# Will this change to a Trainium2 kernel pass its check?

The kernel runs 3 model parts in a row (pythia, phi, minicpm) on the 8 cores of one Trainium2 chip. It is written with Tile and Bass and kept as a source tree under src/, which a build step joins into one file. The check builds it, runs it in the instruction-level simulator with the race detector on, and compares the outputs with a reference. The source before the change passes.

## The change

~~~diff
--- a/src/common/stream.py
+++ b/src/common/stream.py
@@ -1,5 +1,5 @@
 from src.common.order import hold
-RING = 12
+RING = 8
 class Load:
     def __init__(self, tiles, *pieces, row=None):
         self.tiles, self.pieces, self.row = tiles if isinstance(tiles, list) else [tiles], pieces, row
--- a/src/minicpm/loads.py
+++ b/src/minicpm/loads.py
@@ -43,7 +43,6 @@
     k.stream.run("absorbed", loads, after, FLIGHT)
 def load_main(k, after):
     k.stream.run("main", k.wg.loads(k.ins["w_gate"], k.ins["w_up"]), after)
-    k.stream.flush(late=True)
 def _down(k, tiles, first):
     src = k.ins["w_down"][0 : KT_F * P, :].rearrange("(p t) n -> p t n", p=P)
     return [Load(tile_, (tile_[:], src[:, t : t + 1])) for t, tile_ in enumerate(tiles, first)]
@@ -53,6 +52,7 @@
     k.wd = Sliced(WD_CUTS, [*k.wd_late, *k.wd_early])
     rest = Load(k.wdr, (k.wdr[:], k.ins["w_down"][KT_F * P :, :]))
     k.stream.run("w_down", [rest, *_down(k, k.wd_late[:1], 0)], after)
+    k.stream.flush(late=True)
 def load_down_rest(k, after):
     k.stream.run("w_down_rest", _down(k, k.wd_late[1:], 1), after)
 
--- a/src/minicpm/plan.py
+++ b/src/minicpm/plan.py
@@ -14,7 +14,7 @@
 )
 IDLE = dict(
     latents=(0, 1), queries=(4, 2), received=(2, 1), keys_2a=(6, 1), keys_2b=(4, 1),
-    keys_3a=(6, 1), tail=(3, 1), context=(2, 1), before_fetch=(5, 4), mix=(2, 8), x2=(0, 10), activation=(2, 4),
+    keys_3a=(6, 1), tail=(3, 1), context=(2, 1), before_fetch=(5, 4), mix=(2, 8), x2=(0, 8), activation=(2, 4),
     hid=(2, 1), shares=(0, 6),
 )
 def plan():
--- a/src/phi/weave.py
+++ b/src/phi/weave.py
@@ -75,8 +75,10 @@
     down_first(k, 0, 6, range(3, 5))
     down_first(k, 6, JT - 2)
     down_last(k, JT - 2)
-def out(k, following):
+def out(k, following, prepare):
     k.part.append(k.part_last)
-    down_rest(k, *range(CHUNKS - 1))
+    down_rest(k, 0)
+    prepare()
+    down_rest(k, *range(1, CHUNKS - 1))
     return finish_first(k, following)
 
--- a/src/schedule.py
+++ b/src/schedule.py
@@ -50,8 +50,8 @@
         phi_weave.down(phi, lambda: minicpm_weave.repeat_angles(minicpm))
         settled = phi.exchange.settle()
         stage("phi.out", minicpm_loads.load_absorbed, minicpm, settled)
-        stage("minicpm.head", minicpm_weave.prepare, minicpm)
-        arrived = phi_weave.out(phi, minicpm)
+        prepare = lambda: minicpm_weave.prepare(minicpm)
+        arrived = stage("minicpm.head", phi_weave.out, phi, minicpm, prepare)
         fill = phi_down.last_chunk(phi)
         minicpm_weave.head(minicpm, phi, fill)
         stage("minicpm.query", minicpm_loads.load_down_early, minicpm, arrived)
~~~

## Review

The diff shrinks RING in src/common/stream.py from 12 to 8, moves flush(late=True) from load_main into the w_down load, and moves prepare into phi_weave.out. This look reads src/common/stream.py from the first hunk: what does RING bound, and what does flush with late set do to the stores that are held?

~~~text
$ cat -n src/common/stream.py | sed -n '1,75p'
1	from src.common.order import hold
2	RING = 12
3	class Load:
4	    def __init__(self, tiles, *pieces, row=None):
5	        self.tiles, self.pieces, self.row = tiles if isinstance(tiles, list) else [tiles], pieces, row
6	class Stream:
7	    def __init__(self, tc):
8	        self.tc, self.nc, self.turn, self.stores, self.late = tc, tc.nc, 0, [], []
9	        self.sems = [tc.alloc_semaphore(f"bulk{n}") for n in range(RING)]
10	        self.row_sems = [tc.alloc_semaphore(f"rows{n}") for n in range(2)]
11	        self.ranks = {}
12	    def run(self, name, loads, after=None, flight=RING):
13	        sp, done, counts = self.nc.sync, {}, [0] * RING
14	        begun = self.turn
15	        with self.tc.tile_critical(name=name, done=done):
16	            if after is not None:
17	                hold(self.tc, self.tc.active_crit_inst, after, "stream gate")
18	            for load in loads:
19	                n, before = self.turn % RING, (self.turn - flight) % RING
20	                if self.turn - flight >= begun:
21	                    sp.wait_ge(self.sems[before], counts[before])
22	                for out, in_ in load.pieces:
23	                    sp.dma_start(out=out, in_=in_, max_dma_last_dim=load.row).then_inc(self.sems[n], 16)
24	                counts[n] += 16 * len(load.pieces)
25	                done.setdefault((self.sems[n], counts[n]), []).extend(load.tiles)
26	                self.turn += 1
27	        self.flush()
28	    def flush(self, late=False, after=None):
29	        for out, in_ in [*self.stores, *(self.late if late else [])]:
30	            store = self.store_now(self.nc.sync, out, in_)
31	            if after is not None:
32	                hold(self.tc, store.ins, after, "store gate")
33	        self.stores, self.late = [], [] if late else self.late
34	    def piece(self, out, in_, engine=None):
35	        return (engine or self.nc.sync).dma_start(out=out, in_=in_)
36	    def rows(self, name, tiles, pieces):
37	        sem = self.row_sems[0]
38	        self.row_sems.reverse()
39	        with self.tc.tile_critical(name=name, done={(sem, 16 * len(pieces)): tiles}):
40	            for out, in_ in pieces:
41	                self.nc.scalar.dma_start(out=out, in_=in_).then_inc(sem, 16)
42	    def rank(self, engine):
43	        if id(engine) not in self.ranks:
44	            self.ranks[id(engine)] = engine.partition_id()
45	        return self.ranks[id(engine)]
46	    def store(self, out, in_, late=False):
47	        (self.late if late else self.stores).append((out, in_))
48	    def store_now(self, engine, out, in_):
49	        return engine.dma_start(out=out, in_=in_, cond=self.rank(engine) == 0)
~~~

RING sets the number of bulk semaphores and the default flight (lines 9 and 12); a load waits for counts[before] at line 21; flush issues late stores on nc.sync at lines 29-30. The second hunk is in src/minicpm/loads.py: what flight do its runs pass?

~~~text
$ cat -n src/minicpm/loads.py | sed -n '1,65p'
1	from src.common.base import P
2	from src.common.stream import Load
3	from src.common.transpose import as_row, load_columns
4	from src.common.weights import Sliced, model_slices
5	from src.minicpm.config import BL, C, KT_F, ROW_COS, ROW_GC, ROW_SIN, WD_CUTS, WD_EARLY, WQ_CUTS
6	FLIGHT = 4
7	def load_small(k):
8	    load_columns(k, k.gat, "g_a")
9	    rows = k.rows
10	    k.stream.rows("angles", [rows], [
11	        (rows[:, ROW_COS : ROW_COS + 16], k.ins["cos"][:, :]), (rows[:, ROW_SIN : ROW_SIN + 16], k.ins["sin"][:, :]),
12	        (rows[:, ROW_GC : ROW_GC + C], as_row(k.ins["g_c"])),
13	    ])
14	def load_g_m(k):
15	    load_columns(k, k.gmt, "g_m")
16	def _cut(tile_, out, src, pieces):
17	    n = out.shape[1] // pieces
18	    return [Load(tile_, (out[:, a : a + n], src[:, a : a + n])) for a in range(0, n * pieces, n)]
19	def _latents(k, i):
20	    src = k.ins["lat_past"].rearrange("b (p t) c -> b p (t c)", p=P)[i]
21	    return Load(k.lat[i], (k.lat[i][:].rearrange("p t c -> p (t c)"), src))
22	def _rot(k, pair):
23	    src = k.ins["rot_past"][2 * pair : 2 * pair + 2].rearrange("b (p t) r -> (b p) (t r)", t=32)
24	    return Load(k.rot[pair], (k.rot[pair][:].rearrange("p t r -> p (t r)"), src))
25	def load_front(k):
26	    columns = lambda t, n: t[:, 0 : n * 480].rearrange("p (t n) -> p t n", t=n)
27	    w_q = [
28	        Load(t, (columns(t, b - a), model_slices(k.ins["w_q"], a, b)))
29	        for t, (a, b) in zip(k.wq, WQ_CUTS.cuts)
30	    ]
31	    w_uk = Load(k.wuk, (k.wuk[:], k.ins["w_uk"].rearrange("(p k) h e -> p k (h e)", p=P)))
32	    w_kv = Load(k.wkv, (k.wkv[:], model_slices(k.ins["w_kv"], 0, 20)))
33	    k.stream.run("front", [w_q[0], w_uk, w_kv, *w_q[1:]])
34	def load_cache(k):
35	    k.stream.run("cache", [_rot(k, 0), _latents(k, 0), _latents(k, 1), _rot(k, 1), _latents(k, 2)])
36	def load_absorbed(k, after):
37	    latents = k.ins["lat_past"].rearrange("b (p t) c -> b p (t c)", p=P)[BL - 1]
38	    w_uv = k.ins["w_uv"].rearrange("(p k) h e -> p (k h e)", p=P)
39	    w_o = k.ins["w_o"].rearrange("(j q c) n -> q j (c n)", j=4, c=5)
40	    loads = _cut(k.lat[BL - 1], k.lat[BL - 1][:].rearrange("p t c -> p (t c)"), latents, 4)
41	    loads += _cut(k.wuv, k.wuv[:].rearrange("p k h e -> p (k h e)"), w_uv, 5)
42	    loads += [Load(k.wo, (k.wo[:, j].rearrange("p c n -> p (c n)"), w_o[:, j])) for j in range(4)]
43	    k.stream.run("absorbed", loads, after, FLIGHT)
44	def load_main(k, after):
45	    k.stream.run("main", k.wg.loads(k.ins["w_gate"], k.ins["w_up"]), after)
46	    k.stream.flush(late=True)
47	def _down(k, tiles, first):
48	    src = k.ins["w_down"][0 : KT_F * P, :].rearrange("(p t) n -> p t n", p=P)
49	    return [Load(tile_, (tile_[:], src[:, t : t + 1])) for t, tile_ in enumerate(tiles, first)]
50	def load_down_early(k, after):
51	    k.stream.run("w_down_early", _down(k, k.wd_early, KT_F - WD_EARLY), after)
52	def load_down(k, after):
53	    k.wd = Sliced(WD_CUTS, [*k.wd_late, *k.wd_early])
54	    rest = Load(k.wdr, (k.wdr[:], k.ins["w_down"][KT_F * P :, :]))
55	    k.stream.run("w_down", [rest, *_down(k, k.wd_late[:1], 0)], after)
56	def load_down_rest(k, after):
57	    k.stream.run("w_down_rest", _down(k, k.wd_late[1:], 1), after)
~~~

FLIGHT is 4 and load_absorbed passes it at line 43; every other run printed in that file takes the default; load_main ends at line 46 with the late flush. From the moved flush and from IDLE in the plan hunk: which lines put stores in the late list, which call flush, and where are IDLE keys and load_main, load_down used?

~~~text
$ grep -rnE 'late=|\.flush\(|\.late\b|IDLE|idle\(|load_main|load_down|stream\.run|stream\.store|store_now|settle\(|prepare|FLIGHT|RING' src
src/pythia/down.py:42:    k.exchange.settle()
src/pythia/down.py:44:    k.exchange.settle()
src/pythia/down.py:45:    k.stream.flush(late=True)
src/pythia/plan.py:36:    live("down", "phi.up", recvs_late=[[P, N_CORES, NL]] * 2, xres_late=[[P, NL]] * 2)
src/pythia/loads.py:18:    k.stream.run(f"wqkv{first}", loads[first:last])
src/pythia/loads.py:21:    k.stream.run("wup", [bias_load(k), bias, *k.wup.loads(k.ins["w_up"])])
src/pythia/loads.py:24:    k.stream.run("wdown", wo_loads(k) + w_down)
src/schedule.py:49:        phi.stream.flush(late=True)
src/schedule.py:51:        settled = phi.exchange.settle()
src/schedule.py:53:        stage("minicpm.head", minicpm_weave.prepare, minicpm)
src/schedule.py:57:        stage("minicpm.query", minicpm_loads.load_down_early, minicpm, arrived)
src/schedule.py:65:        phi.stream.flush(late=True)
src/common/handover.py:45:    k.stream.store(out_rows(k, i)[:, 0:NL], y[:], late=True)
src/common/handover.py:46:    k.stream.store(out_rows(k, i)[:, NL:], landing[:, NL:], late=True)
src/common/handover.py:51:        k.stream.store_now(engine, k.out[:, columns], landing[:, columns])
src/common/layer.py:16:        self.stream.flush(late=True)
src/common/stream.py:2:RING = 12
src/common/stream.py:8:        self.tc, self.nc, self.turn, self.stores, self.late = tc, tc.nc, 0, [], []
src/common/stream.py:9:        self.sems = [tc.alloc_semaphore(f"bulk{n}") for n in range(RING)]
src/common/stream.py:12:    def run(self, name, loads, after=None, flight=RING):
src/common/stream.py:13:        sp, done, counts = self.nc.sync, {}, [0] * RING
src/common/stream.py:19:                n, before = self.turn % RING, (self.turn - flight) % RING
src/common/stream.py:27:        self.flush()
src/common/stream.py:28:    def flush(self, late=False, after=None):
src/common/stream.py:29:        for out, in_ in [*self.stores, *(self.late if late else [])]:
src/common/stream.py:30:            store = self.store_now(self.nc.sync, out, in_)
src/common/stream.py:33:        self.stores, self.late = [], [] if late else self.late
src/common/stream.py:46:    def store(self, out, in_, late=False):
src/common/stream.py:47:        (self.late if late else self.stores).append((out, in_))
src/common/stream.py:48:    def store_now(self, engine, out, in_):
src/common/exchange.py:30:            self.settle()
src/common/exchange.py:32:    def settle(self):
src/phi/down.py:52:    k.exchange.settle()
src/phi/weave.py:8:from src.phi.loads import load_down, load_qkv, load_wo
src/phi/weave.py:18:    load_down(k)
src/phi/loads.py:7:    k.stream.run("phi_up", [*k.wup.loads(k.ins["w_up"]), bias_load(k)])
src/phi/loads.py:16:    k.stream.run("phi_qkv", loads + k.wv.loads(k.ins["w_v"]))
src/phi/loads.py:20:def load_down(k):
src/phi/loads.py:21:    k.stream.run("phi_down", _down(k, k.wdown_first, 0))
src/phi/loads.py:24:    k.stream.run("phi_wo", _down(k, k.wdown_last, len(k.wdown_first)) + wo_loads(k))
(77 lines in all)
~~~

Late stores come from src/common/handover.py lines 45-46; the list was cut at 40 of 77 lines, so the IDLE users and the minicpm callers were not shown. Line 49 and line 65 of src/schedule.py also flush late. This look, from the hunk in src/schedule.py: in what order do the stages run around phi_weave.out and prepare?

~~~text
$ cat -n src/schedule.py | sed -n '14,80p'
14	STAGES = (
15	    "pythia.head", "pythia.pass_two", "pythia.attend", "pythia.up", "pythia.down", "pythia.sums",
16	    "phi.head", "phi.up", "phi.qk", "phi.v", "phi.down", "phi.out",
17	    "minicpm.head", "minicpm.query", "minicpm.keys", "minicpm.attention", "minicpm.mix", "minicpm.ffn",
18	)
19	def run(arena, pythia, phi, minicpm):
20	    def stage(name, trace, *args):
21	        arena.enter(name)
22	        return trace(*args)
23	    stage("pythia.head", pythia_head.head, pythia)
24	    stage("pythia.pass_two", pythia_weave.pass_two, pythia)
25	    stage("pythia.attend", pythia_weave.attend, pythia)
26	    stage("pythia.up", pythia_up.up, pythia)
27	    stage("pythia.down", pythia_loads.load_residual, pythia, phi)
28	    phi_loads.load_up(phi)
29	    handed = len(phi.xg)
30	    pythia_down.down(pythia, range(0, 3))
31	    with block(pythia, pythia_down.traffic(pythia, phi), alternate=True):
32	        stage("pythia.sums", pythia_down.sums, pythia, phi)
33	        pythia_down.hand_on(pythia, phi)
34	        pythia_down.down(pythia, range(3, 4))
35	        phi_norm.gains(phi)
36	        phi.xres = pythia.y
37	        pythia_down.last_sum(pythia)
38	        stage("phi.head", phi_weave.head, phi)
39	    stage("phi.up", phi_weave.up, phi, lambda: pythia_down.late_sums(pythia, handed))
40	    arena.enter("phi.qk")
41	    late = pythia_down.late_traffic(pythia, handed)
42	    with block(phi, phi_down.traffic(phi, minicpm), late, minicpm_queries.traffic(minicpm)):
43	        pythia_down.late_collects(pythia, handed)
44	        phi_weave.qk(phi)
45	        stage("phi.v", minicpm_loads.load_small, minicpm)
46	        minicpm_loads.load_front(minicpm)
47	        phi_weave.v(phi)
48	        stage("phi.down", minicpm_loads.load_cache, minicpm)
49	        phi.stream.flush(late=True)
50	        phi_weave.down(phi, lambda: minicpm_weave.repeat_angles(minicpm))
51	        settled = phi.exchange.settle()
52	        stage("phi.out", minicpm_loads.load_absorbed, minicpm, settled)
53	        stage("minicpm.head", minicpm_weave.prepare, minicpm)
54	        arrived = phi_weave.out(phi, minicpm)
55	        fill = phi_down.last_chunk(phi)
56	        minicpm_weave.head(minicpm, phi, fill)
57	        stage("minicpm.query", minicpm_loads.load_down_early, minicpm, arrived)
58	        minicpm_weave.query(minicpm, fill)
59	        phi_down.send_rest(phi)
60	        stage("minicpm.keys", minicpm_weave.keys, minicpm)
61	        stage("minicpm.attention", minicpm_weave.attention, minicpm)
62	        stage("minicpm.mix", minicpm_weave.mix, minicpm)
63	        minicpm_weave.mixed(minicpm)
64	        phi_down.finish_rest(phi)
65	        phi.stream.flush(late=True)
66	        stage("minicpm.ffn", minicpm_weave.ffn, minicpm)
~~~

src/schedule.py enters phi.out and then minicpm.head, and phi_weave.out ran at line 54 after minicpm.head was already entered, so entry precedes out before and after the change. Prepare ran before out and would now run inside it. From the prepare lines in the src/schedule.py hunk: what does minicpm_weave.prepare take, and where does load_main stand?

~~~text
$ cat -n src/minicpm/weave.py | sed -n '1,80p'
1	from src.common.base import BF16, KD, P
2	from src.common.matmul import warm
3	from src.minicpm.attention import (
4	    context, exponentiate, negated_max, new_context, normalize_context, rope_scores, scores, softmax_sums,
5	    spread_reciprocals, weights,
6	)
7	from src.minicpm.consts import constants, late_constants, new_latent_constants, repeat_angles, rope_constants
8	from src.minicpm.ffn import (
9	    apply_g_m, clear_gate_slots, down, gate_up, gated_activation, hid_transposes, load_silu_table, residual,
10	    rms_of_x2, send_out, send_shares, square_x2, sum_of_squares, sum_shares,
11	)
12	from src.minicpm.keys import early_latents, latents, rot_evacuations, rot_transposes
13	from src.minicpm.latent import new_latent, new_latent_columns, new_latent_rows, new_latent_values, new_scores
14	from src.minicpm.loads import load_down, load_down_rest, load_g_m, load_main
15	from src.minicpm.mix import apply_w_o, apply_w_uv, open_w_o, send_mix, send_x2, transpose_mix, transpose_x2
16	from src.minicpm.plan import AT, IDLE
17	from src.minicpm.queries import (
18	    absorb_w_uk, project_new_latent, project_queries, queries_to_sbuf, receive_queries, rms_of_x, rms_to_columns,
19	    send_new_latent, send_queries, transpose_w_uk, transpose_x,
20	)
21	def idle(k, where, **how):
22	    bank, count = IDLE[where]
23	    return warm(k, k.ps[bank][:], count, **how)
24	def banks(k, *numbers):
25	    k.ps |= {n: k.bank("ps", [P, 512]) for n in numbers}
26	    k.ps16 |= {n: k.ps[n][:].bitcast(BF16) for n in numbers}
27	def prepare(k):
28	    banks(k, 2, 3, 4, 5, 6, 7)
29	    constants(k)
30	    k.nc.scalar.preload_act_table_set("natural_log_exp_and_others")
31	    rope_constants(k)
32	    transpose_w_uk(k)
33	    new_latent_constants(k)
34	def head(k, phi, fill):
35	    transpose_x(k)
36	    fill(2)
37	    rms_of_x(k, phi.recv_first[0 : k.x.shape[0]].rearrange("p c n -> p (c n)"))
38	def query(k, fill):
39	    project_queries(k, range(0, 10))
40	    project_new_latent(k)
41	    send_new_latent(k)
42	    project_queries(k, range(10, KD))
43	    rms_to_columns(k)
44	    queries_to_sbuf(k)
45	    fill(2)
46	    k.queries_ready = absorb_w_uk(k)
47	    send_queries(k)
48	    fill(2)
49	    rot_transposes(k, 0)
50	    fill(2)
51	    rot_evacuations(k, 0, "va")
52	    fill()
53	def keys(k):
54	    load_main(k, k.queries_ready)
55	    banks(k, 0, 1)
56	    k.kt = {}
57	    load_g_m(k)
58	    late_constants(k)
59	    early_latents(k, 0)
60	    new_latent_rows(k)
61	    idle(k, "latents")
62	    early_latents(k, 1)
63	    rot_transposes(k, 1)
64	    idle(k, "queries")
65	    new_latent(k)
66	def attention(k):
67	    k.kt[2], k.kt[3] = k.fresh("kt"), k.fresh("kt")
68	    receive_queries(k)
69	    idle(k, "received")
70	    rot_evacuations(k, 1, "aa")
71	    new_latent_values(k)
72	    rope_scores(k, 0, range(4))
73	    scores(k, 0, 0)
74	    scores(k, 0, 1)
75	    new_latent_columns(k)
76	    latents(k, 2, 0, "aa")
77	    idle(k, "keys_2a")
78	    scores(k, 0, 2)
79	    new_scores(k)
80	    scores(k, 0, 3)
~~~

prepare takes banks 2 to 7 at line 28 and then calls constants at line 29 and transpose_w_uk at line 32; keys takes banks 0 and 1 after load_main at line 54. Does down_rest take new banks after the prepare call? This follows from the src/phi/weave.py hunk.

~~~text
$ cat -n src/phi/down.py | sed -n '1,75p'
1	from src.common.base import ALU, CHUNKS, P
2	from src.common.exchange import Traffic
3	from src.common.handover import collect, hand_over, landings
4	from src.common.heads import JT, output_products, output_steps
5	from src.common.matmul import Woven
6	from src.common.partials import chunk, chunk_banks, chunk_pipeline, evacuate, in_place, scatter, sum_up
7	from src.common.pipeline import Step, pipeline
8	from src.common.transpose import copy
9	from src.phi.config import NT
10	def traffic(k, following):
11	    k.recv = [k.recv_first, k.recv_last]
12	    slots = ("sum0", "sum1", "x", "out0", "out1")
13	    return Traffic(slots, [*k.recv, *landings(k, range(NT)), following.x])
14	def _hid(k, tt):
15	    return lambda j: k.hid[:, j, tt * P : (tt + 1) * P]
16	def down_first(k, j0, j1, chunks=range(CHUNKS)):
17	    for j in range(j0, j1):
18	        for c in chunks:
19	            k.pe.matmul(k.acc0[c][:], _hid(k, 0)(j), chunk(k.wdown[j][:], c), start=j == 0, stop=False)
20	def down_last(k, j0):
21	    steps = [
22	        Step(
23	            lambda c=c: output_products(k, k.acc0[c][:], 0, c, _hid(k, 0), features=range(j0, JT), first=False),
24	            [(engine, lambda c=c, letter=letter: evacuate(k, letter, k.part[0], c, k.acc0[c]))],
25	        )
26	        for c, (engine, letter) in enumerate(((k.dve, "v"), (k.act, "a")) * CHUNKS) if c < CHUNKS
27	    ]
28	    done = [k.hid, k.mixT, k.mixR, *k.wo, *k.wdown[j0:]]
29	    pipeline(k, "phi_down0", steps, CHUNKS, emptied=[k.part[0], *k.acc0], filled=done)
30	    scatter(k, "sum0", k.recv[0], k.part[0])
31	def down_rest(k, *chunks):
32	    products = lambda n, ps: output_products(k, ps, 1, chunks[n], _hid(k, 1))
33	    parts, done = [(k.part[1], c) for c in chunks], [k.hid, k.mixT, k.mixR, *k.wo, *k.wdown]
34	    chunk_pipeline(k, f"phi_down{chunks[0] + 1}", min(2, len(chunks)), parts, products, filled=done)
35	def last_chunk(k):
36	    c, bank = CHUNKS - 1, chunk_banks(k, 1)[0]
37	    steps = output_steps(k, bank[:], 1, c, _hid(k, 1))
38	    return Woven(lambda step: step(), [(step,) for step in [*steps, lambda: evacuate(k, "a", k.part[1], c, bank)]])
39	def send_rest(k):
40	    scatter(k, "sum1", k.recv[1], k.part[1])
41	    collect(k, 0)
42	def residual(k):
43	    for x, rest in zip(k.xres, (k.rest_first, k.rest_last)):
44	        k.pool.tensor_tensor(out=rest[:], in0=x[:], in1=k.bsum[:], op=ALU.add)
45	def finish_first(k, following):
46	    sum_up(k, 0, k.rest_first[:])
47	    rows = k.y[0][0 : following.x.shape[0], :]
48	    arrival = hand_over(k, "x", following.x, rows)
49	    copy(k, "v", following.xs[:], rows)
50	    return arrival
51	def finish_rest(k):
52	    k.exchange.settle()
53	    sum_up(k, 1, k.rest_last[:], places=in_place(k.recv[1]))
54	    collect(k, 1)
~~~

down_rest calls chunk_pipeline (src/common/partials.py) with min(2, len(chunks)) at line 34, and last_chunk takes chunk_banks(k, 1) at line 36. With down_rest(k, 0) alone and then range(1, CHUNKS - 1) after prepare, how many banks does chunk_pipeline take, under which tag, and in which turn against banks 2 to 7?

~~~text
$ cat -n src/common/partials.py | sed -n '1,50p'
1	from src.common.base import ALU, CHUNKS, CW, F32, N_CORES, P
2	from src.common.pipeline import Step, pipeline
3	from src.common.transpose import copy
4	def chunk(w, c):
5	    return w.rearrange("p (r c n) -> p c r n", r=N_CORES, c=CHUNKS)[:, c]
6	def chunk_banks(k, count):
7	    return [k.bank("chunk", [P, N_CORES, CW]) for _ in range(count)]
8	def evacuate(k, engine, part, c, ps):
9	    return copy(k, engine, part[:, :, c * CW : (c + 1) * CW], ps[:])
10	def chunk_pipeline(k, name, depth, chunks, products, **done):
11	    tiles, steps = chunk_banks(k, depth), []
12	    for n, (part, c) in enumerate(chunks):
13	        ps = tiles[n % depth]
14	        frees = [part] * all(part is not other for other, _ in chunks[n + 1 :])
15	        frees += [ps] * (n + depth >= len(chunks))
16	        empty = lambda part=part, c=c, ps=ps: evacuate(k, "a", part, c, ps)
17	        steps.append(Step(lambda n=n, ps=ps: products(n, ps[:]), [(k.act, empty)], frees))
18	    pipeline(k, name, steps, depth, **done)
19	def scatter(k, slot, recv, part):
20	    k.exchange.send(slot, (recv[:], part[:]), rearrange="R p S n -> S p R n")
21	    k.exchange.arrive(slot, recv)
22	def in_place(recv):
23	    pairs = recv[:, 4:8].rearrange("p c n -> p (c n)").bitcast(F32).rearrange("p (c n) -> p c n", c=2)
24	    return recv[:, 0:4], pairs, pairs[:, 0]
25	def sum_up(k, i, *terms, engine=None, places=None):
26	    recv, (four, two, one) = k.recv[i], places or (k.four[:], k.two[:], k.one[:])
27	    add = lambda out, a, b: (engine or k.dve).tensor_tensor(out=out, in0=a, in1=b, op=ALU.add)
28	    k.exchange.arrivals_only(add(four, recv[:, 0:4], recv[:, 4:8]))
29	    add(two, four[:, 0:2], four[:, 2:4])
30	    add(one, two[:, 0], two[:, 1])
31	    for term in terms[:-1]:
32	        add(one, one, term)
33	    add(k.y[i][:], one, terms[-1])
~~~

chunk_pipeline takes depth banks under the name chunk (lines 7 and 11), so the split likely takes one bank before prepare and two after it; the turn against banks 2 to 7 was not shown. From k.bank at line 7 of src/common/partials.py: where is bank defined, which pool does it draw from with how many slots, how many chunks are there, and which phi and minicpm lines take banks?

~~~text
$ grep -rnE '\.bank\(|def bank|banks\(|psum|PSUM|bufs=|^CHUNKS|CHUNKS.*= [0-9]|chunk_pipeline\(|"(ps|chunk)"|acc0|x2=|"x2"|load_main\(|load_down\(k' src
src/pythia/down.py:13:    chunk_pipeline(
src/pythia/norm.py:6:    ps = k.bank("gains", [P, KD, 4])
src/pythia/norm.py:37:    ps = k.bank("turned", [P, t1 - t0, len(tiles) * P], BF16)
src/pythia/weave.py:9:    qkv_banks(k, 2)
src/pythia/weave.py:39:    qkv_banks(k, 3)
src/pythia/head.py:48:    idle = k.bank("warm", [P, T])[:]
src/pythia/head.py:65:    qkv_banks(k, 0)
src/pythia/head.py:80:    qkv_banks(k, 1)
src/pythia/plan.py:8:    live.banks(warm=[3], gains=[6], trig=[2], qkv=[0, 1, 2, 3, 4, 5, 0, 1])
src/pythia/plan.py:9:    live.banks(turned=[4, 5, 6, 7, 4, 5, 6, 7, 4, 5, 6, 7, 6, 7, 6])
src/pythia/plan.py:10:    live.banks(turned_heads=[0, 1, 5, 6], scores=[2], probs=[3], values=[7], mix=[6], bup=[4])
src/pythia/plan.py:11:    live.banks(up=[4, 5, 0, 1], chunk=[0, 1, 2, 3, 2, 3, 0, 1])
src/pythia/plan.py:31:    live.banks(owned=[4, 5, 6, 7])
src/pythia/up.py:8:    ps = k.bank("bup", [P, JT], BF16)
src/pythia/up.py:12:    k.up[f] = k.bank("up", [P, T])
src/pythia/attention.py:13:    sc = k.bank("scores", [P, T])
src/pythia/attention.py:21:    ps = k.bank("probs", [P, NT, P], BF16)
src/pythia/attention.py:27:        k.av[i] = k.bank("values", [P, HL, E + 1])
src/pythia/qkv.py:6:    ps = k.bank("trig", [P, ROT, 2 * NT])
src/pythia/qkv.py:11:def qkv_banks(k, i):
src/pythia/qkv.py:12:    k.qkv[i] = [k.bank("qkv", [P, 3, 2, E]) for _ in range(2)]
src/common/partials.py:6:def chunk_banks(k, count):
src/common/partials.py:7:    return [k.bank("chunk", [P, N_CORES, CW]) for _ in range(count)]
src/common/partials.py:10:def chunk_pipeline(k, name, depth, chunks, products, **done):
src/common/partials.py:11:    tiles, steps = chunk_banks(k, depth), []
src/common/handover.py:22:    banks = [k.bank("owned", [P, n, P]) for n in (4, 1)]
src/common/base.py:8:PSUM = bass.MemoryType.PSUM
src/common/base.py:15:CHUNKS = NL // CW
src/common/layer.py:27:    def bank(self, name, shape, dtype=F32):
src/common/layer.py:28:        return self.arena.bank(f"{self.name}.{name}", shape, dtype)
src/common/arena.py:4:from src.common.base import BANK_BYTES, BF16, F32, PSUM
src/common/arena.py:21:    def banks(self, **turns):
src/common/arena.py:95:        self.sbuf = ctx.enter_context(tc.tile_pool(name="sbuf", bufs=1))
src/common/arena.py:96:        self.psum = ctx.enter_context(tc.tile_pool(name="psum", bufs=1, space=PSUM))
src/common/arena.py:122:    def bank(self, name, shape, dtype):
src/common/arena.py:125:        return self.psum.tile(shape, dtype, name=f"{name.replace('.', '_')}_b{turn[-1]}", offset=turn[-1] * BANK_BYTES)
src/common/heads.py:28:    ps = k.bank("turned_heads", [E, 2 * HL, P], BF16)
src/common/heads.py:58:    ps = k.bank("mix", [P, 3, P], BF16)
src/phi/down.py:19:            k.pe.matmul(k.acc0[c][:], _hid(k, 0)(j), chunk(k.wdown[j][:], c), start=j == 0, stop=False)
src/phi/down.py:23:            lambda c=c: output_products(k, k.acc0[c][:], 0, c, _hid(k, 0), features=range(j0, JT), first=False),
(71 lines in all)
~~~

Each bank comes from a turn list: src/common/arena.py lines 122-125 place it at turn times BANK_BYTES, and src/common/base.py line 15 sets CHUNKS to NL // CW; the phi and minicpm lists were cut off. Lists of this kind stand in src/pythia/plan.py lines 8-11, so src/phi/plan.py likely holds phi's. Which banks does chunk get in turn for phi, and how many turns are listed?

~~~text
$ cat -n src/phi/plan.py | sed -n '1,50p'
1	from src.common.arena import Lives
2	from src.common.base import D, F32, KD, N_CORES, NL, P
3	from src.common.heads import E, FL, HL, JT, NQ
4	from src.phi.config import DOWN_EARLY, GROUP, ROT, T, NT, WQKV_CUTS, WUP_CUTS
5	def plan():
6	    live = Lives("phi")
7	    live.banks(spread=[7], up=[0, 1, 2, 3, 4, 5])
8	    live.banks(qk=[6, 0], v=[3, 4], turned_heads=[2, 5], scores=[6, 5, 0, 1], probs=[6, 0], values=[1, 6], mix=[0, 1])
9	    live.banks(chunk=[7, 2, 5, 3, 4, 0, 1, 0])
10	    live("pythia.down", "head", columns=[P, 2, KD])
11	    live("pythia.down", "up", wup=WUP_CUTS.tiles(FL), bout=[P, 2, NL])
12	    live("pythia.down", "v", bqkv=[P, 3, NL])
13	    live("pythia.down", "qk", xg=[[P, KD, P + 2], [P, KD, P]])
14	    live("pythia.down", "up", F32, gbf=[P, KD, 2])
15	    live("pythia.down", "up", F32, stats=[[P, N_CORES * 6]] * NT)
16	    live("head", "up", F32, mv=[P, NT, 2], s32=[P, 2, NT])
17	    live("up", "qk", F32, scaled=[P, GROUP, T])
18	    live("up", "qk", F32, copies=2, shifts=[P, GROUP, T])
19	    live("head", "up", s16=[[P, 2, NT]] * 2)
20	    live("up", "up", bup=[P, JT])
21	    live("up", "v", wqk=WQKV_CUTS.tiles(NQ, 2))
22	    live("up", "v", hT=[P, KD, T], wv=WQKV_CUTS.tiles(NQ), cos=[P, NT, ROT], sin=[P, NT, ROT])
23	    live("up", "minicpm.query", wdown_first=[[P, D]] * DOWN_EARLY)
24	    live("qk", "minicpm.query", wdown_last=[[P, D]] * (JT - DOWN_EARLY))
25	    live("up", "down", F32, spread=[P, 2, T], saved=[P, JT, NT, P + 2], up_bias=[P, JT], bupf=[P, JT], bsum=[P, NL])
26	    live("up", "v", F32, cos2=[P, NT, 2 * ROT], sin2=[P, NT, 2 * ROT])
27	    live("qk", "v", F32, neg=[P, NT, HL])
28	    live("qk", "v", F32, full=[P, 2, NQ], rot_a=[P, 2, HL, 2 * ROT], rot_b=[P, 2, HL, 2 * ROT])
29	    live("qk", "v", qk=[P, NT, 2 * HL, E], qkT=[E, 2 * HL, T])
30	    live("qk", "down", p=[[P, HL, (tt + 1) * P] for tt in range(NT)])
31	    live("qk", "down", F32, sums=[P, NT, HL])
32	    live("v", "down", mix=[P, NT, 3 * P])
33	    live("qk", "minicpm.query", hid=[P, JT, T], mixR=[P, T])
34	    live("qk", "minicpm.head", recv_first=[P, N_CORES, NL])
35	    live("qk", "minicpm.mix", recv_last=[P, N_CORES, NL])
36	    live("v", "down", v=[P, NT, NQ])
37	    live("qk", "minicpm.query", wo=[[P, D]] * 3)
38	    live("down", "down", pT=[[P, HL, tt + 1, P] for tt in range(NT)])
39	    live("down", "down", F32, rinv=[P, NT, HL])
40	    live("down", "minicpm.query", mixT=[P, 2, T])
41	    live("down", "down", part_first=[P, N_CORES, NL])
42	    live("out", "minicpm.mix", part_last=[P, N_CORES, NL])
43	    live("down", "minicpm.head", F32, rest_first=[P, NL])
44	    live("down", "minicpm.mix", F32, rest_last=[P, NL])
45	    live("out", "minicpm.head", four=[P, 4, NL])
46	    live("out", "minicpm.ffn", y=[[P, NL]] * NT)
47	    live("out", "minicpm.head", F32, two=[P, 2, NL], one=[P, NL])
48	    return live
~~~

phi's chunk list at line 9 has eight turns: 7, 2, 5, 3, 4, 0, 1, 0. The split asks for 1 + 2 banks where one call of depth 2 stood, so last_chunk would come one turn later. This look, from the bank line found earlier: does src/common/arena.py wrap the list or stop at its end?

~~~text
$ cat -n src/common/arena.py | sed -n '84,140p'
84	        at[new] = lowest
85	        insort(placed, (lowest, lowest + new.bytes, new), key=lambda p: p[0])
86	    return at
87	class Arena:
88	    def __init__(self, ctx, tc, stages, plans):
89	        self.stages, self.now, self.layers = stages, -1, {}
90	        self.tiles = {name: tiles for plan in plans for name, tiles in plan.tiles.items()}
91	        self.turns = {name: turn for plan in plans for name, turn in plan.turns.items()}
92	        limit = tc.nc.sbuf_bytes_remaining // ALIGN * ALIGN
93	        height = pack([s for specs, _ in self.tiles.values() for s in specs], stages, limit)
94	        assert height <= limit, f"the plan needs {height} of {limit} bytes"
95	        self.sbuf = ctx.enter_context(tc.tile_pool(name="sbuf", bufs=1))
96	        self.psum = ctx.enter_context(tc.tile_pool(name="psum", bufs=1, space=PSUM))
97	    def serve(self, layer, name):
98	        self.layers.setdefault(name, []).append(layer)
99	    def enter(self, stage):
100	        self.now += 1
101	        assert self.stages[self.now] == stage, f"{stage} where {self.stages[self.now]} is due"
102	        for name, (specs, wrap) in self.tiles.items():
103	            plan, attribute = name.split(".")
104	            if specs[0].copies > 1:
105	                continue
106	            if specs[0].last == self.now - 1:
107	                for layer in self.layers[plan]:
108	                    delattr(layer, attribute)
109	            if specs[0].first == self.now:
110	                tile = wrap([self.place(s) for s in specs])
111	                for layer in self.layers[plan]:
112	                    setattr(layer, attribute, tile)
113	    def close(self):
114	        assert self.now == len(self.stages) - 1, f"ends in {self.stages[self.now]}"
115	    def place(self, spec):
116	        assert spec.first <= self.now <= spec.last, f"{spec.name} in {self.stages[self.now]}"
117	        at = spec.at + spec.taken % spec.copies * spec.stride
118	        spec.taken += 1
119	        return self.sbuf.tile(spec.shape, spec.dtype, name=spec.name, offset=at)
120	    def fresh(self, name):
121	        return self.place(self.tiles[name][0][0])
122	    def bank(self, name, shape, dtype):
123	        turn = self.turns[name]
124	        turn.append(turn.pop(0))
125	        return self.psum.tile(shape, dtype, name=f"{name.replace('.', '_')}_b{turn[-1]}", offset=turn[-1] * BANK_BYTES)
~~~

Line 124 of src/common/arena.py rotates the list, so an extra turn returns to the first entry, 7, instead of stopping. The bank for last_chunk would then be 7, which prepare takes just before as ps. From prepare's banks call: which lines of src/minicpm use ps bank 7, what is minicpm's ps turn list, and what are the x2 idles?

~~~text
$ grep -rnE 'ps(16)?\[7\]|ps(16)?\[[a-z(]|live\.banks|banks\(k|, 7\b|\(7,|x2=|AT = |AT\[|load_down\(|\b7:|=7\b' src/minicpm
src/minicpm/latent.py:16:    rows = [k.ps[b][:, 0 : C + ROT] for b in AT.new_rows]
src/minicpm/mix.py:8:    first, second, third = (k.ps[b] for b in AT.mixed)
src/minicpm/mix.py:32:        k.pe.transpose(k.ps16[bank][:, 0:P], k.mrecv[:, c::5], k.ident[:])
src/minicpm/mix.py:33:        src = k.ps[bank][:, 0:64].rearrange("p (r j i) -> p j r i", r=N_CORES, j=4)
src/minicpm/mix.py:38:        by_hand(k, k.ps[bank][0:B, 0 : NL // 2], k.ident[0:B, 0:B], x, start=True)
src/minicpm/mix.py:44:                out = k.ps[bank][32 * j : 32 * j + 32, 0 : NL // 2]
src/minicpm/mix.py:48:        copy(k, "va"[half], k.part[:, cols], k.ps[bank][:, 0 : NL // 2])
src/minicpm/mix.py:50:    banks = [k.ps[b] for b in AT.turned_x2]
src/minicpm/queries.py:67:        copy(k, "va"[n], dst[:, h, 0:C], groups[h])
src/minicpm/queries.py:71:    regions = [k.ps16[b][:, 0 : HL * B] for b in AT.received]
src/minicpm/weave.py:23:    return warm(k, k.ps[bank][:], count, **how)
src/minicpm/weave.py:24:def banks(k, *numbers):
src/minicpm/weave.py:26:    k.ps16 |= {n: k.ps[n][:].bitcast(BF16) for n in numbers}
src/minicpm/weave.py:28:    banks(k, 2, 3, 4, 5, 6, 7)
src/minicpm/weave.py:55:    banks(k, 0, 1)
src/minicpm/weave.py:125:    load_down(k, k.mix_left)
src/minicpm/plan.py:7:AT = SimpleNamespace(
src/minicpm/plan.py:8:    rows=6, w_uk=(7, 5), turned_x=(3, 4), queries=2, rms=5, new=7, absorbed=(3, 4), rope=5,
src/minicpm/plan.py:9:    rot=((6, 7), (5, 5)), early_keys=(((2, 3), (4, 5)), ((0, 1), (2, 3))), new_rows=(6, 7),
src/minicpm/plan.py:10:    received=(4, 0, 1), scores=((0, 1, 2, 3), (4, 5, 6, 7)), late_keys=((4, 5), (6, 7)), new_columns=7, new_scores=7,
src/minicpm/plan.py:12:    mixed=(0, 1, 2), turned_mix=(7, 0, 1, 3, 4), w_o=(2, 6), turned_x2=(3, 4),
src/minicpm/plan.py:13:    gate_up=5, squares=7, turned_hid=(0, 1, 3, 4), shares=(2, 7, 0), out=6,
src/minicpm/plan.py:17:    keys_3a=(6, 1), tail=(3, 1), context=(2, 1), before_fetch=(5, 4), mix=(2, 8), x2=(0, 10), activation=(2, 4),
src/minicpm/plan.py:22:    live.banks(ps=(2, 3, 4, 5, 6, 7, 0, 1))
src/minicpm/attention.py:39:                k.pe.transpose(k.ps[banks[s]][:, col : col + H], words, k.identf[rows, rows])
src/minicpm/attention.py:43:        copy(k, engines[s], dst, k.ps[banks[s]][:, 0 : n * H])
src/minicpm/ffn.py:43:    groups = [(k.ps16[bank], slice(32 * g, 32 * g + 32)) for g, bank in enumerate(AT.turned_hid)]
src/minicpm/ffn.py:64:                out = k.ps[bank][32 * g : 32 * g + 32, 0 : n * NB]
src/minicpm/ffn.py:71:        copy(k, engine, k.psend[:, s : s + n].rearrange("p s n -> p (s n)"), k.ps[bank][:, 0 : n * NB])
src/minicpm/loads.py:52:def load_down(k, after):
src/minicpm/keys.py:11:        copy(k, engines[u], dst[:, u], k.ps16[bank].rearrange("p (u n i s) -> p u i n s", u=2, n=4, i=2)[:, u])
src/minicpm/keys.py:17:            last = k.pe.transpose(k.ps[b][:, 64 * n : 64 * n + 64], words[rows, :], k.identf[rows, rows])
src/minicpm/keys.py:22:    src = k.ps[banks[g]][:].rearrange("w (n j s) -> w n j s", j=2, s=64)
src/minicpm/keys.py:41:    free = [k.kt[i], k.lat[i], k.identf, *(k.ps[b] for banks in AT.early_keys[i] for b in banks)]
~~~

ps turns are 2, 3, 4, 5, 6, 7, 0, 1 (plan line 22), so prepare's ps[7] is bank 7; AT uses 7 for w_uk, new and rot (lines 8-9), and project_new_latent runs after prepare. The phi chunk would lie on a live ps[7]. From arena line 125: what does the tile pool in the library do when a tile at a given offset overlaps one still in use?

~~~text
$ grep -rnE '(already|been|was|is) (released|freed|overwritten|replaced)|[Uu]se.after.(release|free)|overlap.*(tile|release|offset)|(tile|release|offset).*overlap|[Dd]eadlock|offset: *(int|Optional)|stale|released tile' lib/concourse
(library or docs, not printed)
~~~

The library grep pointed to lines 119-146 of lib/concourse/tile_scheduler.py: tile_raise_deadlock serves a scheduling frame in which something can no longer go on; unless its on_deadlock hook raises, it raises a DeadlockException, and any slot waits go into the text. It did not show how an overlapping offset is handled in the pool, so that step is likely, not read. Does the check on the changed kernel stop on the bank 7 wait?

## Verdict

1. The change splits down_rest (src/phi/weave.py) around prepare. src/phi/down.py line 34 takes min(2, len(chunks)) banks per call, so one call with 2 banks becomes calls with 1 and likely 2 (the value of CHUNKS was not printed).
2. src/phi/plan.py line 9 lists chunk=7, 2, 5, 3, 4, 0, 1, 0. If the accumulators acc0 take the first five (their allocation was not read), down_rest had 0 and 1, and last_chunk (down.py line 36) had 0.
3. Now the split takes 0, then 1 and 0, and last_chunk takes a ninth turn. src/common/arena.py line 124 rotates the list, so that turn is bank 7.
4. prepare (src/minicpm/weave.py line 28, plan lines 8 and 22) has already placed ps[7] there, with w_uk, and AT.new=7 and rot use it again later. The new chunk tile likely waits for the release of ps[7], whose later uses follow behind it in program order. In tile_scheduler.py lines 119-146, the DeadlockException, raised unless the on_deadlock hook itself raises, carries any slot waits in its text. How the pool treats the overlap was not read; a bad read is the alternative.
5. RING 8: FLIGHT is 4, and other runs wait on the load eight turns back, on the same semaphore (stream.py lines 19-24). The clearing between runs was not read, so this is open.
6. The late flush now follows load_down (weave.py line 125); its readers and the lifetime of y were only partly read, so this is open. The fewer x2 idles were not followed further.
7. Step 4 weighs most.

Forecast: deadlock.

## The check

~~~text
tile_stack_pythia_phi_minicpm_b.py: 49 modules, 2406 lines
E   concourse.bass_interp.DeadlockException: Deadlock detected!
E   Tile phi_chunk_b7_7856 (needed by I-7879, InstMatmult from src/common/heads.py:70) is waiting for a slot of tag 'offset=14336 bytes=2048 bufs=1 align_bytes=32' of pool 'psum' (bufs=1); all of that tag's slots are held by minicpm_ps_b7_7757.
E   Tile minicpm_wg_0_8198 (needed by I-9840, InstRemoteWaitInc from src/common/stream.py:15) is waiting for a slot of tag 'offset=0 bytes=16000 bufs=1 align_bytes=32' of pool 'sbuf' (bufs=1); live tiles on the bytes of that tag's free slots: minicpm_wq_0_7383, minicpm_wq_1_7384.
E   If the tiles on a line above must be live at the same time, raise bufs= for their tag or give some of them another tag.
E   If tiles on the same bytes must be live at the same time, give one of them other bytes, for example with offset= or a larger ring window.
Core 0 deadlocked waiting for tile slot phi_chunk_b7_7856 (space=PSUM, bytes=262144, tag=Some("offset=14336 bytes=2048 bufs=1 align_bytes=32_psum_98")) in I-7879
Core 0 deadlocked waiting for tile slot minicpm_wg_0_8198 (space=SB, bytes=2048000, tag=Some("offset=0 bytes=16000 bufs=1 align_bytes=32_sbuf_95")) in I-9840
(cores stuck: [0]; every core's waits and its program are in check.log)
1 failed
~~~

## Finding the cause

The build stops because phi_chunk_b7_7856 waits for the slot held by minicpm_ps_b7_7757. The second waiter, minicpm_wg_0_8198, lies on the bytes of minicpm_wq_0 and minicpm_wq_1. The turn list must be counted: where is phi's acc0 allocated, and what is the value of CW that sets CHUNKS?

~~~text
$ grep -rnE 'chunk_banks\(|^CW|^NL|^D,|^D =|^CHUNKS|\bCW =|acc0 =|k\.part\b.*=|part_first|part_last|last_chunk|down_rest' src
src/pythia/plan.py:35:    live("down", "phi.up", part_last=[P, N_CORES, NL])
src/pythia/loads.py:26:    k.part, k.recv = [*k.parts, k.part_last], [*k.recvs, *k.recvs_late]
src/schedule.py:55:        fill = phi_down.last_chunk(phi)
src/common/partials.py:6:def chunk_banks(k, count):
src/common/partials.py:11:    tiles, steps = chunk_banks(k, depth), []
src/common/base.py:10:D = 2560
src/common/base.py:13:NL = D // N_CORES
src/common/base.py:14:CW = 64
src/common/base.py:15:CHUNKS = NL // CW
src/phi/down.py:29:    pipeline(k, "phi_down0", steps, CHUNKS, emptied=[k.part[0], *k.acc0], filled=done)
src/phi/down.py:31:def down_rest(k, *chunks):
src/phi/down.py:35:def last_chunk(k):
src/phi/down.py:36:    c, bank = CHUNKS - 1, chunk_banks(k, 1)[0]
src/phi/weave.py:7:from src.phi.down import down_first, down_last, down_rest, finish_first, residual
src/phi/weave.py:59:    k.acc0, k.part = chunk_banks(k, CHUNKS), [k.part_first]
src/phi/weave.py:79:    k.part.append(k.part_last)
src/phi/weave.py:80:    down_rest(k, 0)
src/phi/weave.py:82:    down_rest(k, *range(1, CHUNKS - 1))
src/phi/plan.py:41:    live("down", "down", part_first=[P, N_CORES, NL])
src/phi/plan.py:42:    live("out", "minicpm.mix", part_last=[P, N_CORES, NL])
src/minicpm/weave.py:14:from src.minicpm.loads import load_down, load_down_rest, load_g_m, load_main
src/minicpm/weave.py:131:    load_down_rest(k, send_x2(k))
src/minicpm/ffn.py:57:        by_hand(k, out, k.s4[:], k.part[:, NB * g : NB * g + NB], start=True)
src/minicpm/loads.py:56:def load_down_rest(k, after):
src/minicpm/loads.py:57:    k.stream.run("w_down_rest", _down(k, k.wd_late[1:], 1), after)
~~~

acc0 takes CHUNKS banks at src/phi/weave.py line 59, and CHUNKS is NL // CW with NL = 2560 // N_CORES and CW = 64. The split also ends one pipeline before part[1] is complete, with part among its frees in each half. From the import at line 2 of src/common/partials.py: what do frees, emptied and filled bind in pipeline?

~~~text
$ cat -n src/common/pipeline.py | sed -n '1,60p'
1	class Step:
2	    def __init__(self, fill, empty, frees=()):
3	        self.fill, self.empty, self.frees = fill, empty, list(frees)
4	def pipeline(k, name, steps, depth, filled=(), emptied=()):
5	    full, free = k.pipes
6	    done, after = {}, []
7	    count = 0
8	    for step in steps:
9	        count += len(step.empty)
10	        after.append(count)
11	        done[free, count] = step.frees
12	    done[free, count] = [*done[free, count], *emptied]
13	    done[full, len(steps)] = list(filled)
14	    with k.tc.tile_critical(name=name, done=done):
15	        for n, step in enumerate(steps):
16	            if n >= depth:
17	                k.pe.wait_ge(free, after[n - depth])
18	            step.fill().then_inc(full, 1)
19	            for engine in dict.fromkeys(engine for engine, _ in step.empty):
20	                engine.wait_ge(full, n + 1)
21	            for _, evacuate in step.empty:
22	                evacuate().then_inc(free, 1)
~~~

The check printed two waiting tiles, phi_chunk_b7_7856 and minicpm_wg_0_8198; the short output may leave out others. Which lines of check.log name tiles that wait for a slot or hold one, and is any wait named besides these two?

~~~text
$ grep -rnE 'waiting for a slot|waiting for tile slot|held by|DeadlockException' check.log
29588:Core 0 deadlocked waiting for tile slot phi_chunk_b7_7856 (space=PSUM, bytes=262144, tag=Some("offset=14336 bytes=2048 bufs=1 align_bytes=32_psum_98")) in instruction I-7879
29589:Core 0 deadlocked waiting for tile slot minicpm_wg_0_8198 (space=SB, bytes=2048000, tag=Some("offset=0 bytes=16000 bufs=1 align_bytes=32_sbuf_95")) in instruction I-9840
38835:E   concourse.bass_interp.DeadlockException: Deadlock detected!
38836:E   Tile phi_chunk_b7_7856 (needed by I-7879, InstMatmult from src/common/heads.py:70) is waiting for a slot of tag 'offset=14336 bytes=2048 bufs=1 align_bytes=32' of pool 'psum' (bufs=1); all of that tag's slots are held by minicpm_ps_b7_7757.
38837:E   Tile minicpm_wg_0_8198 (needed by I-9840, InstRemoteWaitInc from src/common/stream.py:15) is waiting for a slot of tag 'offset=0 bytes=16000 bufs=1 align_bytes=32' of pool 'sbuf' (bufs=1); live tiles on the bytes of that tag's free slots: minicpm_wq_0_7383, minicpm_wq_1_7384.
~~~

src/common/pipeline.py lines 8-12 enter each step's frees, and emptied, in done at counts of the free semaphore, and line 13 enters filled at a count of full; and check.log names the same two waits, phi_chunk_b7_7856 and minicpm_wg_0_8198. With CHUNKS = 2560 / 8 / 64 = 5, given the 8 cores, the turns can be counted. Does a ninth turn in phi's chunk list let the build finish and the run pass?

The build stops because phi_chunk_b7_7856 needs the slot held by minicpm_ps_b7_7757. In src/phi/plan.py line 9 chunk lists eight turns: acc0 takes five (src/phi/weave.py line 59), down_rest took 0 and 1, last_chunk took 0. The change splits down_rest at src/phi/weave.py lines 80-82, so src/phi/down.py line 34 takes 1 + 2 banks: 0, then 1 and 0. last_chunk is the ninth request, 5 + 1 + 2 + 1, and src/common/arena.py line 124 rotates back to 7. prepare has already placed ps[7] there and project_new_latent likely uses it later, so its release stands behind the fill that waits for it. The wg_0 wait on wq_0 and wq_1 is likely a consequence, as queries stand behind the same stop.

~~~diff
--- a/src/phi/plan.py
+++ b/src/phi/plan.py
@@ -6,7 +6,7 @@
     live = Lives("phi")
     live.banks(spread=[7], up=[0, 1, 2, 3, 4, 5])
     live.banks(qk=[6, 0], v=[3, 4], turned_heads=[2, 5], scores=[6, 5, 0, 1], probs=[6, 0], values=[1, 6], mix=[0, 1])
-    live.banks(chunk=[7, 2, 5, 3, 4, 0, 1, 0])
+    live.banks(chunk=[7, 2, 5, 3, 4, 0, 1, 0, 0])
     live("pythia.down", "head", columns=[P, 2, KD])
     live("pythia.down", "up", wup=WUP_CUTS.tiles(FL), bout=[P, 2, NL])
     live("pythia.down", "v", bqkv=[P, 3, NL])
~~~

The build should no longer wait on bank 7: chunks 0 to 3 use banks 0, 1, 0, 1 and last_chunk uses bank 0, as before the change. The check likely passes; the moved late flush was not read to its end.

~~~text
tile_stack_pythia_phi_minicpm_b.py: 49 modules, 2406 lines
Relative error of output 0 in the simulator: 3.986e-03
Relative error of output 1 in the simulator: 5.793e-03
Relative error of output 2 in the simulator: 7.377e-03
1 passed
~~~

## Why

The change splits down_rest in src/phi/weave.py. Since src/phi/down.py line 34 takes min(2, len(chunks)) banks per call, one request for two chunk banks becomes requests for one and two. With five for acc0 and one for last_chunk, phi now asks for nine, while src/phi/plan.py line 9 lists eight turns. src/common/arena.py line 124 rotates the list, so last_chunk gets bank 7, already placed by prepare as minicpm's ps[7]. Tile's scheduler stopped the build: phi_chunk_b7_7856 waited for the slot held by minicpm_ps_b7_7757. It also named minicpm_wg_0_8198. Adding a ninth turn, 0, with the rest of the change kept, cleared both waits, and the check passed. In this kernel, eight chunk banks on eight turns and nine on nine held, while nine on eight wrapped onto a live bank and deadlocked.

Read before the verdict: src/common/stream.py:1-75, src/minicpm/loads.py:1-65, src/schedule.py:14-80, src/minicpm/weave.py:1-80, src/phi/down.py:1-75, src/common/partials.py:1-50, src/phi/plan.py:1-50, src/common/arena.py:84-140.
